# Will this change to a Trainium2 kernel pass its check?

The kernel runs 3 model parts in a row (gte, moonl, ernie) on the 8 cores of one Trainium2 chip. It is written with Tile and Bass and kept as a source tree under src/, which a build step joins into one file. The check builds it, runs it in the instruction-level simulator with the race detector on, and compares the outputs with a reference. The source before the change passes.

## The change

~~~diff
--- a/src/common/sems.py
+++ b/src/common/sems.py
@@ -6,10 +6,10 @@
     "sm", "rd", "dg", "st", "p", "pv", "ls", "nm",
     "nz", "ns", "nc", "nq", "ng", "nl", "nr", "nt", "no",
     "mtd", "op", "gt", "up", "ga", "hd", "dn", "pt", "su",
-    "ro", "mt8", "mtp", "mtc", "lt", "la", "lx", "lz", "ltt", "rk", "rq", "qx", "lp", "kn", "ke", "qo_d", "qo_a", "ko", "rx", "y1", "y3",
+    "ro", "mt8", "mtp", "mtc", "lt", "la", "lx", "lz", "ltt", "rk", "rq", "qx", "lp", "kn", "ke", "qo_d", "qo_a", "ko", "rx", "y1", "fp", "fs",
     "kp", "kev_a", "kev_d", "eq", "er", "erp", "es", "em", "emp", "ew", "ev", "en", "eo", "er2", "er3", "ex", "eg", "eh", "ed", "ef", "ey",
     "rwp", "rw",
-    "hi", "xa", "xx1", "xp1_1", "xp1_2", "xp1_3", "l0", "xk", "xl", "xn", "xr", "xm", "xx2", "xp2_1", "xp2_2", "xp2_3", "l1", "xy", "xo", "xh", "x2A", "xf", "sent",
+    "hi", "xa", "xx1", "xp1_1", "xp1_2", "xp1_3", "l0", "xk", "xl", "xn", "xr", "xm", "xx2", "xp2_1", "xp2_2", "xp2_3", "l1", "xe", "xy", "xo", "xh", "x2A", "xf", "sent",
     "s_mix", "s_x1", "s_part", "s_lat", "s_mmix", "s_h2", "s_mpart", "s_y",
     "done0", "done1", "done2",
 )
--- a/src/ernie/attn.py
+++ b/src/ernie/attn.py
@@ -1,7 +1,7 @@
 from src.common.isa import ACT, ALU, AX, spread
 from src.common.stream import landed
 from src.ernie.config import COLS, NK, SCALE, SEQ, SPLIT
-PARTS = ((3, 0, SPLIT), (4, SPLIT, NK - SPLIT))
+PARTS = ((3, 0, SPLIT), (7, SPLIT, NK - SPLIT))
 def bank(k, part):
     b, _, n = PARTS[part]
     return k.bank.f32(b, COLS * n).rearrange("p (t c) -> p t c", c=COLS)
--- a/src/ernie/plan.py
+++ b/src/ernie/plan.py
@@ -10,7 +10,7 @@
 MLP = stack(W2, W3, ("ewo", (P, 8, 1024), BF), ("ewu", (P, 8, 384), BF))
 PARTNER = stack(moonl.BASE, moonl.ACT["x2"][0], ("x6", (P, 2, 8, 3), BF), ("xoR", (P, 8, 3), F32))
 ACTS = stack(
-    moonl.ACT["x2"][0], moonl.ACT["mact"][0],
+    KEYS["ewg"][0] + 6 * KB, W1,
     ("esq", (P, 2, 8, 3), BF), ("exg", (P, 2, 8, 3), F32), ("ers", (P, 6), F32), ("eh6", (P, 2, 8, 3), BF), ("qk", (P, 10, 6), F32), ("et", (P, 9, 6), F32), ("eq6", (P, 9, 6), BF),
     ("m1", (P, 48), F32), ("m2", (P, 48), F32), ("m3", (48, 1), F32), ("dg", (48, 48), BF), ("pT", (P, 11, 48), BF), ("pn", (P, 48), F32), ("pvn", (P, 48), F32), ("tot", (P, 48), F32),
     ("emix", (P, 48), BF), ("xoS", (P, 8, 3), F32), ("ex2", (P, 8, 3), F32), ("esq2", (P, 8, 3), BF), ("exg2", (P, 8, 3), F32), ("ers2", (P, 3), F32), ("eh2", (P, 8, 3), BF), ("h2A", (P, 8, 24), BF),
--- a/src/ernie/qkv.py
+++ b/src/ernie/qkv.py
@@ -5,7 +5,7 @@
 from src.common.stream import landed
 def act(k):
     act, e, s = k.nc.scalar, k.e, k.s
-    act.wait_ge(s.y3, 1)
+    act.wait_ge(s.fs, 4)
     act.wait_ge(s.xy, GOT)
     act.activation(e.esq[:], e.x6[:], ACT.Square).then_inc(s.nq, 1)
     act.wait_ge(s.ns, 7)
@@ -29,7 +29,7 @@
     pe.matmul(k.bank.f32(2, 54), k.c.swap_f[:], e.qk[:, 0:9].rearrange("p j n -> p (j n)"), start=True, stop=True).then_inc(s.erp, 1)
 def dve(k):
     dve, e, s = k.nc.vector, k.e, k.s
-    dve.wait_ge(s.y3, 1)
+    dve.wait_ge(s.fs, 4)
     dve.wait_ge(s.xy, GOT)
     dve.tensor_tensor(e.exg[:], e.x6[:], spread(cast(col(k, "ernie_g_a"), 3), 1, 2), op=ALU.mult).then_inc(s.ng, 1)
     dve.wait_ge(s.ng, 5)
--- /dev/null
+++ b/src/moonl/first.py
@@ -0,0 +1,36 @@
+from src.common import exchange
+from src.common.exchange import GOT
+from src.common.isa import ALU
+from src.moonl.config import CFG
+def out(k):
+    return k.bank.f32(0, 96).rearrange("p (m s n) -> p s m n", m=8, s=4)
+def pe(k):
+    pe, m, s = k.nc.tensor, k.m, k.s
+    pe.wait_ge(s.hd, 10)
+    for t in range(8):
+        for f, (_, n) in enumerate(CFG.TILES):
+            hid = m.mhid[:n, f].rearrange("p (s n) -> p s n", s=4)[:, :, 0:3]
+            last = pe.matmul(k.bank.f32(0, 96)[:, 12 * t : 12 * t + 12].rearrange("p (s n) -> p s n", s=4), m.mwd[:n, f, t * 128 : (t + 1) * 128], hid,
+                             start=f == 0, stop=f == len(CFG.TILES) - 1)
+    last.then_inc(s.fp, 1)
+def act(k):
+    act, m, s = k.nc.scalar, k.m, k.s
+    act.wait_ge(s.fp, 1)
+    act.copy(m.fpart[:], out(k)[:, 1:4]).then_inc(s.fp, 1)
+def dve(k):
+    dve, m, s = k.nc.vector, k.m, k.s
+    dve.wait_ge(s.fp, 2)
+    dve.tensor_tensor(m.fsum[:], out(k)[:, 0], m.x2[:, :, 0:3], op=ALU.add).then_inc(s.fs, 1)
+    dve.wait_ge(s.xe, 3 * GOT)
+    for j in range(3):
+        dve.wait_ge(s.fs, j + 1)
+        dve.tensor_tensor(k.e.x6[:, 0] if j == 2 else m.fsum[:], m.fsum[:], m.frecv[:, j], op=ALU.add).then_inc(s.fs, 1)
+def pool(k):
+    pool, m, s = k.nc.gpsimd, k.m, k.s
+    pool.wait_ge(s.fp, 2)
+    for x in range(1, 4):
+        exchange.to_die(k, m.frecv[:, x - 1], m.fpart[:, x - 1], x, s.xe, s.sent)
+def pool_on(k):
+    k.nc.gpsimd.wait_ge(k.s.fs, 4)
+    exchange.to_partner(k, k.e.x6[:, 1], k.e.x6[:, 0], k.s.xy, k.s.s_y)
+
--- a/src/moonl/mlp.py
+++ b/src/moonl/mlp.py
@@ -2,6 +2,7 @@
 from src.common.exchange import GOT
 from src.common.isa import ALU
 from src.common.stream import landed
+from src.moonl import first
 from src.moonl.config import CFG
 def pe(k):
     pe, m, s = k.nc.tensor, k.m, k.s
@@ -11,6 +12,7 @@
     pe.wait_ge(s.xx2, 3 * GOT)
     for g in range(4):
         mlp.up_pe(k, CFG, m.h2[:], m.mwg, m.mwu, g, 6)
+    first.pe(k)
     for slot in (1, 2, 3, 0):
         mlp.down_pe(k, CFG, m.mhid, m.mwd, slot, 6)
 def act(k):
@@ -19,22 +21,24 @@
     for g in range(4):
         mlp.up_act(k, CFG, m.mact, g, 6)
     act.preload_act_table_set(norms.TABLES)
+    first.act(k)
     mlp.parts_act(k, CFG, m.mpart, 4, 3)
 def dve(k):
     dve, m, s = k.nc.vector, k.m, k.s
-    x6 = k.e.x6
     for g in range(4):
         mlp.up_dve(k, CFG, m.mact, m.mhid, g, 6)
+    first.dve(k)
+def finish_dve(k):
+    dve, m, s = k.nc.vector, k.m, k.s
     mlp.sum_dve(k, m.x2[:].rearrange("p t n -> p (t n)"), m.mrecv, m.mu[:], (s.xp2_1, s.xp2_2, s.xp2_3), 3)
     dve.wait_ge(s.dn, 8)
-    first = lambda ap: ap.rearrange("p (t n) -> p t n", t=8)[:, :, 0:3]
-    dve.tensor_tensor(x6[:, 0], first(k.bank.f32(4, 512)), first(m.mu[:]), op=ALU.add).then_inc(s.y3, 1)
     dve.tensor_tensor(m.y1T[:].rearrange("p t n -> p (t n)"), k.bank.f32(4, 512), m.mu[:], op=ALU.add).then_inc(s.y1, 1)
 def pool(k):
     s = k.s
+    first.pool(k)
     for x, arrived in ((1, s.xp2_1), (2, s.xp2_2), (3, s.xp2_3)):
         k.nc.gpsimd.wait_ge(s.pt, 3 + x)
         exchange.to_die(k, k.m.mrecv[:, x - 1], k.m.mpart[:, x - 1], x, arrived, s.s_mpart)
-    k.nc.gpsimd.wait_ge(k.s.y3, 1)
-    exchange.to_partner(k, k.e.x6[:, 1], k.e.x6[:, 0], k.s.xy, k.s.s_y)
+        if x == 1:
+            first.pool_on(k)
 
--- a/src/moonl/plan.py
+++ b/src/moonl/plan.py
@@ -15,10 +15,10 @@
 ACT = stack(
     BASE, ACTS_END,
     ("mixR", (64, 8, 128), BF), ("x2", (P, 8, 64), F32), ("xg2", (P, 8, 64), F32), ("rs2", (P, 64), F32), ("h2", (P, 4, 8, 64), BF),
-    ("mact", (P, 2, 512), F32), ("mhid", (P, 6, 256), BF), ("mpart", (P, 3, 512), BF), ("mrecv", (P, 3, 512), BF), ("y1T", (P, 8, 64), BF),
+    ("mact", (P, 2, 512), F32), ("mhid", (P, 6, 256), BF), ("mpart", (P, 3, 512), BF), ("mrecv", (P, 3, 512), BF), ("fpart", (P, 3, 8, 3), F32), ("frecv", (P, 3, 8, 3), F32), ("fsum", (P, 8, 3), F32), ("y1T", (P, 8, 64), BF),
 )
 LATE = {**stack(ACT["xg2"][0], ACT["rs2"][0], ("mu", (P, 512), F32)), **stack(ACT["mact"][0], ACT["mhid"][0], ("mrows", (64, 1024), BF)),
-        **stack(ACT["mpart"][0], ACT["mrecv"][0], ("sq2", (P, 8, 64), BF)), **stack(ACT["mrecv"][0], ACT["y1T"][0], ("mixT", (P, 8, 64), BF))}
+        **stack(ACT["mpart"][0], ACT["mrecv"][0], ("sq2", (P, 8, 64), BF)), **stack(ACT["mrecv"][0], ACT["fpart"][0], ("mixT", (P, 8, 64), BF))}
 ACT_END = ACT["y1T"][0] + 1024
 PLAN = {**KEEP, **MLP, **OUT, **IN, **ATT, **ACT, **LATE}
 
--- a/src/schedule.py
+++ b/src/schedule.py
@@ -76,7 +76,7 @@
     m_rows.pool(k)
     e_oproj.pool(k)
     e_mlp.pool(k)
-    for sem, sends in ((s.s_mpart, 3), (s.s_y, 1), (s.sent, 7)):
+    for sem, sends in ((s.s_mpart, 3), (s.s_y, 1), (s.sent, 10)):
         nc.gpsimd.wait_ge(sem, sends * SENT)
 def pe(k):
     k.pid_pe = k.nc.tensor.partition_id()
@@ -141,6 +141,7 @@
     m_oproj.dve(k)
     m_mlp.dve(k)
     e_qkv.dve(k)
+    m_mlp.finish_dve(k)
     e_attn.dve(k)
     m_rows.dve(k)
     e_oproj.dve(k)
~~~

## Review

The diff moves the ernie ACTS stack base, the attention bank from 4 to 7, and adds an early first-token path. What engine orders does src/schedule.py set around these stages?

~~~text
$ cat -n src/schedule.py | sed -n '1,80p'
1	from types import SimpleNamespace
2	from src.common import arena, attention, consts, params, sems, stream
3	from src.common import exchange, warm
4	from src.common.exchange import FIRST_GOT, SENT
5	from src.ernie import attn as e_attn
6	from src.ernie import keys as e_keys
7	from src.ernie import loads as e_loads
8	from src.ernie import mlp as e_mlp
9	from src.ernie import oproj as e_oproj
10	from src.ernie import plan as e_plan
11	from src.ernie import qkv as e_qkv
12	from src.gte import attn as g_attn
13	from src.gte import loads as g_loads
14	from src.gte import mlp as g_mlp
15	from src.gte import oproj as g_oproj
16	from src.gte import plan as g_plan
17	from src.gte import qkv as g_qkv
18	from src.gte import rows as g_rows
19	from src.gte import turn as g_turn
20	from src.moonl import attn as m_attn
21	from src.moonl import inp as m_inp
22	from src.moonl import lift as m_lift
23	from src.moonl import loads as m_loads
24	from src.moonl import mlp as m_mlp
25	from src.moonl import oproj as m_oproj
26	from src.moonl import plan as m_plan
27	from src.moonl import proj as m_proj
28	from src.moonl import reorder as m_reorder
29	from src.moonl import rows as m_rows
30	def loads(k):
31	    s, gate = k.s, stream.gate
32	    values = e_loads.values(k)
33	    items = g_loads.own(k) + g_loads.up_w(k) + g_loads.down_w(k) + m_loads.queries(k)
34	    items += [gate(s.s_mix, 2 * SENT)] + m_loads.latent(k)
35	    items += [gate(s.s_x1, 3 * SENT)] + m_loads.out_w(k) + m_loads.gate_up_w(k)
36	    items += [gate(s.s_part, 3 * SENT)] + [gate(s.dn, 4)] + e_loads.keys(k)
37	    items += [gate(s.s_lat, 4 * SENT)] + m_loads.down_w(k) + e_loads.small(k) + e_loads.gate_w(k)
38	    items += [gate(s.s_mmix, SENT)] + values
39	    items += [gate(s.s_h2, 3 * SENT)] + e_loads.queries(k)
40	    items += [gate(s.s_mpart, 3 * SENT), gate(s.s_y, SENT)] + e_loads.out_w(k) + e_loads.up_w(k)
41	    return items
42	def sp(k):
43	    nc, s = k.nc, k.s
44	    first = g_loads.inputs(k) + g_loads.out_w(k) + g_loads.gate_w(k)
45	    stream.issue(k, first, window=sems.RING)
46	    k.pid = nc.sync.partition_id()
47	    rest = loads(k)
48	    k.at = stream.places(first + rest)
49	    stream.issue(k, rest, len(first))
50	    for arrived, n, done in ((s.l0, 2, s.done0), (s.l1, 4, s.done1)):
51	        nc.sync.wait_ge(s.rw, n)
52	        nc.sync.wait_ge(arrived, FIRST_GOT)
53	        nc.sync.nop().then_inc(done, 1)
54	def pool(k):
55	    nc, s = k.nc, k.s
56	    consts.pool(k)
57	    g_qkv.pool_zeros(k)
58	    g_turn.pool(k)
59	    g_qkv.pool(k)
60	    exchange.hello(k)
61	    consts.pool_loads(k)
62	    attention.pool(k, k.ga)
63	    g_attn.pool(k)
64	    g_oproj.pool(k)
65	    m_reorder.pool(k)
66	    g_mlp.pool(k)
67	    m_inp.pool(k)
68	    m_proj.pool(k)
69	    m_lift.pool(k)
70	    g_rows.pool(k)
71	    attention.pool(k, k.ma)
72	    e_mlp.clear(k)
73	    m_attn.pool(k)
74	    m_oproj.pool(k)
75	    m_mlp.pool(k)
76	    m_rows.pool(k)
77	    e_oproj.pool(k)
78	    e_mlp.pool(k)
79	    for sem, sends in ((s.s_mpart, 3), (s.s_y, 1), (s.sent, 7)):
80	        nc.gpsimd.wait_ge(sem, sends * SENT)
~~~

Line 40 gates the ewo and up loads on s_mpart and s_y, and line 79 waits for the final sends. What order do the tensor, scalar and vector engines follow in the rest of the file?

~~~text
$ cat -n src/schedule.py | sed -n '80,159p'
80	        nc.gpsimd.wait_ge(sem, sends * SENT)
81	def pe(k):
82	    k.pid_pe = k.nc.tensor.partition_id()
83	    k.nc.tensor.wait_ge(k.s.ones, 1)
84	    warm.keep(k, 6, 7)
85	    g_turn.pe(k)
86	    g_qkv.pe(k)
87	    g_attn.pe(k, k.ga)
88	    g_turn.pe_own(k)
89	    params.pe(k)
90	    g_oproj.pe(k)
91	    g_mlp.pe(k)
92	    m_inp.pe(k)
93	    m_proj.pe(k)
94	    g_rows.pe(k)
95	    e_keys.pe(k)
96	    m_lift.pe(k)
97	    m_attn.pe(k, k.ma)
98	    m_oproj.pe(k)
99	    m_mlp.pe(k)
100	    e_qkv.pe(k)
101	    e_attn.pe(k)
102	    m_rows.pe(k)
103	    e_oproj.pe(k)
104	    e_mlp.pe(k)
105	    e_mlp.finish_pe(k)
106	def act(k):
107	    consts.act_loads(k)
108	    k.nc.scalar.preload_act_table_set("natural_log_exp_and_others")
109	    g_turn.act(k)
110	    g_qkv.act(k)
111	    attention.act(k, k.ga)
112	    g_turn.act_own(k)
113	    g_oproj.act(k)
114	    g_mlp.act(k)
115	    m_inp.act(k)
116	    m_proj.act(k)
117	    e_keys.act(k)
118	    m_lift.act(k)
119	    attention.act(k, k.ma)
120	    m_oproj.act(k)
121	    m_mlp.act(k)
122	    e_qkv.act(k)
123	    e_attn.act(k)
124	    e_oproj.act(k)
125	    e_mlp.act(k)
126	    e_mlp.finish_act(k)
127	def dve(k):
128	    k.pid_dve = k.nc.vector.partition_id()
129	    g_turn.dve(k)
130	    g_qkv.dve(k)
131	    attention.dve(k, k.ga)
132	    params.dve(k)
133	    g_oproj.dve(k)
134	    g_mlp.dve(k)
135	    m_inp.dve(k)
136	    m_proj.dve(k)
137	    g_rows.dve(k)
138	    e_keys.dve(k)
139	    m_lift.dve(k)
140	    attention.dve(k, k.ma)
141	    m_oproj.dve(k)
142	    m_mlp.dve(k)
143	    e_qkv.dve(k)
144	    e_attn.dve(k)
145	    m_rows.dve(k)
146	    e_oproj.dve(k)
147	    e_mlp.dve(k)
148	    e_mlp.finish_dve(k)
149	def run(tc, ins, outs):
150	    nc = tc.nc
151	    k = SimpleNamespace(tc=tc, nc=nc, ins=ins, outs=outs, s=sems.make(tc), bank=arena.Banks(nc), tables=consts.tables(nc))
152	    k.c, k.g, k.m, k.e = (arena.place(nc, p) for p in (consts.PLAN, g_plan.PLAN, m_plan.PLAN, e_plan.PLAN))
153	    s = k.s
154	    k.ga, k.ma = g_attn.describe(k), m_attn.describe(k)
155	    placed = [t[:] for part in (k.c, k.g, k.m, k.e) for t in vars(part).values()] + [k.bank.all[:]]
156	    rows = {s.done0: k.g.land0[:], s.done1: k.m.land1[:]}
157	    done = {(sem, 1): [t] for sem, t in rows.items()} | {(s.done2, 2): [t for t in placed if all(t.tensor.name != r.tensor.name for r in rows.values())]}
158	    with tc.tile_critical(name="layers", done=done):
159	        for program in (sp, pool, pe, act, dve):
~~~

Where does the ernie plan place ACTS, the keys and PARTNER, and which tiles can now share bytes with ACTS?

~~~text
$ cat -n src/ernie/plan.py | sed -n '1,60p'
1	from src.common.arena import END, KB, W0, W1, W2, W3, stack
2	from src.common.isa import BF, F32, P
3	from src.moonl import plan as moonl
4	LATER = moonl.KEEP["latA"][0]
5	KEEP = {**stack(LATER, LATER + 2 * KB, ("h2R", (24, 1024), BF)), **stack(LATER + 2 * KB, LATER + 5 * KB, ("parts", (P, 8, 192), BF)), **stack(LATER + 5 * KB, LATER + 6 * KB, ("x2A", (P, 8, 24), F32))}
6	KEYS = stack(W0, W1, ("kc", (P, 6, 11, 128), BF), ("ewg", (P, 8, 384), BF))
7	CACHE = stack(W3, W3 + 34 * KB, ("kT", (P, 66, 128), BF), ("vc", (P, 6, 11, 128), BF))
8	PROJ = stack(W3 + 34 * KB, END, ("ewq", (P, 8, 1024), BF))
9	SMALL = stack(W2 + 22 * KB + 512, W3, ("ewk", (P, 8, 128), BF), ("ewv", (P, 8, 128), BF), ("ewd", (P, 3, 1024), BF))
10	MLP = stack(W2, W3, ("ewo", (P, 8, 1024), BF), ("ewu", (P, 8, 384), BF))
11	PARTNER = stack(moonl.BASE, moonl.ACT["x2"][0], ("x6", (P, 2, 8, 3), BF), ("xoR", (P, 8, 3), F32))
12	ACTS = stack(
13	    moonl.ACT["x2"][0], moonl.ACT["mact"][0],
14	    ("esq", (P, 2, 8, 3), BF), ("exg", (P, 2, 8, 3), F32), ("ers", (P, 6), F32), ("eh6", (P, 2, 8, 3), BF), ("qk", (P, 10, 6), F32), ("et", (P, 9, 6), F32), ("eq6", (P, 9, 6), BF),
15	    ("m1", (P, 48), F32), ("m2", (P, 48), F32), ("m3", (48, 1), F32), ("dg", (48, 48), BF), ("pT", (P, 11, 48), BF), ("pn", (P, 48), F32), ("pvn", (P, 48), F32), ("tot", (P, 48), F32),
16	    ("emix", (P, 48), BF), ("xoS", (P, 8, 3), F32), ("ex2", (P, 8, 3), F32), ("esq2", (P, 8, 3), BF), ("exg2", (P, 8, 3), F32), ("ers2", (P, 3), F32), ("eh2", (P, 8, 3), BF), ("h2A", (P, 8, 24), BF),
17	    ("eact", (P, 72), F32), ("ehid", (P, 3, 24), BF), ("epart", (P, 192), BF), ("yT", (P, 8, 24), BF),
18	)
19	ROWS = {**stack(moonl.ACT["mhid"][0], moonl.ACT["mpart"][0], ("erows", (24, 1024), BF)), **stack(moonl.ACT["mact"][0] + 2 * KB, moonl.ACT["mhid"][0], ("hrow", (3, 1024), BF))}
20	PLAN = {**KEEP, **KEYS, **CACHE, **PROJ, **SMALL, **MLP, **PARTNER, **ACTS, **ROWS}
~~~

Where does the moonl plan place mwd, mact, mhid, mpart, mrecv and y1T, and what end does each stack have?

~~~text
$ cat -n src/moonl/plan.py | sed -n '1,60p'
1	from src.common.arena import ACTS, ACTS_END, END, KB, LAND, LAND_END, W1, W2, W3, stack
2	from src.common.isa import BF, F32, P
3	KEEP = stack(LAND + 16 * KB, LAND_END, ("land1", (64, 8, 1024), BF), ("latA", (P, 8, 2, 64), BF), ("krA", (96, 8, 64), BF), ("qA", (96, 8, 128), BF))
4	MLP = {**stack(W1, W2, ("mwd", (P, 6, 1024), BF)), **stack(W2, W3, ("mwg", (P, 8, 704), BF), ("mwu", (P, 8, 704), BF))}
5	OUT = stack(W3 + 34 * KB, END, ("mwo", (P, 8, 1024), BF))
6	IN = stack(W3, W3 + 34 * KB, ("wq9", (P, 9, 12, 128), BF), ("wkv", (P, 8, 288), BF), ("lift", (P, 2, 2, 128), BF), ("tab", (64, 2, 16), BF), ("tab8", (64, 2, 8, 16), BF))
7	BASE = ACTS + 1920 + 960 + 1536
8	ATT = stack(
9	    BASE, ACTS_END,
10	    ("msq", (P, 6, 64), BF), ("mxg", (P, 8, 64), F32), ("mrs", (P, 64), F32), ("h", (P, 8, 64), BF), ("csT", (P, 2, 64), BF), ("qn", (P, 8, 64), BF), ("qr", (P, 2, 2, 64), BF),
11	    ("mt", (P, 4, 2, 64), F32), ("kt", (64, 4, 16), F32), ("ss", (64, 1), F32), ("junk", (64, 256), BF), ("lat", (64, 256), BF), ("kr", (64, 32), BF), ("latT", (P, 2, 64), BF),
12	    ("krT", (96, 64), BF), ("latP", (P, 2, 512), BF), ("mq", (P, 2, 512), BF), ("mk", (P, 2, 512), BF), ("mv", (P, 4, 2, 65), BF), ("mpT", (P, 2, 4, 512), BF),
13	    ("mdiag", (P, 8, 128), BF), ("mmx", (P, 8), F32), ("mrc", (P, 2, 4), F32), ("mix", (P, 4, 128), BF),
14	)
15	ACT = stack(
16	    BASE, ACTS_END,
17	    ("mixR", (64, 8, 128), BF), ("x2", (P, 8, 64), F32), ("xg2", (P, 8, 64), F32), ("rs2", (P, 64), F32), ("h2", (P, 4, 8, 64), BF),
18	    ("mact", (P, 2, 512), F32), ("mhid", (P, 6, 256), BF), ("mpart", (P, 3, 512), BF), ("mrecv", (P, 3, 512), BF), ("y1T", (P, 8, 64), BF),
19	)
20	LATE = {**stack(ACT["xg2"][0], ACT["rs2"][0], ("mu", (P, 512), F32)), **stack(ACT["mact"][0], ACT["mhid"][0], ("mrows", (64, 1024), BF)),
21	        **stack(ACT["mpart"][0], ACT["mrecv"][0], ("sq2", (P, 8, 64), BF)), **stack(ACT["mrecv"][0], ACT["y1T"][0], ("mixT", (P, 8, 64), BF))}
22	ACT_END = ACT["y1T"][0] + 1024
23	PLAN = {**KEEP, **MLP, **OUT, **IN, **ATT, **ACT, **LATE}
~~~

In the plans ewg ends KEYS, and ACTS now starts at ewg base plus 6 KB and must end by W1. What are W0, W1, ACTS, ACTS_END and how does stack check its limit?

~~~text
$ cat -n src/common/arena.py | sed -n '1,70p'
1	from types import SimpleNamespace
2	from src.common.isa import BF, F32, P
3	KB = 1024
4	CONST, CONST_END = 16 * KB, 21 * KB
5	LAND, LAND_END = 21 * KB, 58 * KB
6	ACTS, ACTS_END = 58 * KB, 97 * KB
7	W0, W1, W2, W3, END = 97 * KB, 125 * KB, 137 * KB, 171 * KB, 223 * KB + 512
8	BANK = 512
9	def place(nc, plan):
10	    return SimpleNamespace(**{n: nc.alloc_sbuf_tensor_at(n, list(shape), dtype, offset=off) for n, (off, shape, dtype) in plan.items()})
11	def stack(start, end, *items):
12	    plan, at = {}, start
13	    for name, shape, dtype in items:
14	        size = 4 if dtype == F32 else 2
15	        for n in shape[1:]:
16	            size *= n
17	        plan[name] = (at, shape, dtype)
18	        at += (size + 31) // 32 * 32
19	    assert at <= end, (items[0][0], at, end)
20	    return plan
21	class Banks:
22	    def __init__(self, nc):
23	        self.all = nc.alloc_psum_tensor("banks", [P, 8 * BANK], F32)
24	    def f32(self, bank, cols, rows=(0, P), at=0):
25	        return self.all[rows[0]:rows[1], bank * BANK + at : bank * BANK + at + cols]
26	    def bf(self, bank, cols, rows=(0, P), at=0):
27	        return self.all[rows[0]:rows[1], bank * BANK + at // 2 : bank * BANK + (at + cols) // 2].bitcast(BF)
~~~

ACTS sums to 5312 bytes from offset 122368, inside W1 at 128000. The hazards include the reuse of bank 0, bank 4 and bank 7, fpart and frecv over mpT, and the counts of xe, sent and fs. Which waits stand in the moonl mlp code?

~~~text
$ cat -n src/moonl/mlp.py | sed -n '1,45p'
1	from src.common import exchange, mlp, norms
2	from src.common.exchange import GOT
3	from src.common.isa import ALU
4	from src.common.stream import landed
5	from src.moonl.config import CFG
6	def pe(k):
7	    pe, m, s = k.nc.tensor, k.m, k.s
8	    for name in ("mwg", "mwu", "mwd"):
9	        landed(k, pe, name)
10	    pe.wait_ge(s.no, 5)
11	    pe.wait_ge(s.xx2, 3 * GOT)
12	    for g in range(4):
13	        mlp.up_pe(k, CFG, m.h2[:], m.mwg, m.mwu, g, 6)
14	    for slot in (1, 2, 3, 0):
15	        mlp.down_pe(k, CFG, m.mhid, m.mwd, slot, 6)
16	def act(k):
17	    act, m, s = k.nc.scalar, k.m, k.s
18	    act.preload_act_table(CFG.FUNC)
19	    for g in range(4):
20	        mlp.up_act(k, CFG, m.mact, g, 6)
21	    act.preload_act_table_set(norms.TABLES)
22	    mlp.parts_act(k, CFG, m.mpart, 4, 3)
23	def dve(k):
24	    dve, m, s = k.nc.vector, k.m, k.s
25	    x6 = k.e.x6
26	    for g in range(4):
27	        mlp.up_dve(k, CFG, m.mact, m.mhid, g, 6)
28	    mlp.sum_dve(k, m.x2[:].rearrange("p t n -> p (t n)"), m.mrecv, m.mu[:], (s.xp2_1, s.xp2_2, s.xp2_3), 3)
29	    dve.wait_ge(s.dn, 8)
30	    first = lambda ap: ap.rearrange("p (t n) -> p t n", t=8)[:, :, 0:3]
31	    dve.tensor_tensor(x6[:, 0], first(k.bank.f32(4, 512)), first(m.mu[:]), op=ALU.add).then_inc(s.y3, 1)
32	    dve.tensor_tensor(m.y1T[:].rearrange("p t n -> p (t n)"), k.bank.f32(4, 512), m.mu[:], op=ALU.add).then_inc(s.y1, 1)
33	def pool(k):
34	    s = k.s
35	    for x, arrived in ((1, s.xp2_1), (2, s.xp2_2), (3, s.xp2_3)):
36	        k.nc.gpsimd.wait_ge(s.pt, 3 + x)
37	        exchange.to_die(k, k.m.mrecv[:, x - 1], k.m.mpart[:, x - 1], x, arrived, s.s_mpart)
38	    k.nc.gpsimd.wait_ge(k.s.y3, 1)
39	    exchange.to_partner(k, k.e.x6[:, 1], k.e.x6[:, 0], k.s.xy, k.s.s_y)
~~~

Which waits and banks does the ernie qkv stage hold?

~~~text
$ cat -n src/ernie/qkv.py | sed -n '1,75p'
1	from src.common.consts import col
2	from src.common.exchange import GOT
3	from src.common.isa import ACT, ALU, cast, spread
4	from src.common.norms import act_rstd
5	from src.common.stream import landed
6	def act(k):
7	    act, e, s = k.nc.scalar, k.e, k.s
8	    act.wait_ge(s.y3, 1)
9	    act.wait_ge(s.xy, GOT)
10	    act.activation(e.esq[:], e.x6[:], ACT.Square).then_inc(s.nq, 1)
11	    act.wait_ge(s.ns, 7)
12	    act_rstd(k, k.bank.f32(0, 6), 1024, k.c.eps[:, 1:2], 4, e.ers[:])
13	def pe(k):
14	    pe, e, s = k.nc.tensor, k.e, k.s
15	    pe.wait_ge(s.nq, 5)
16	    for t in range(8):
17	        last = pe.matmul(k.bank.f32(0, 6).rearrange("p (s n) -> p s n", s=2), k.c.ones[:], e.esq[:, :, t, :], start=t == 0, stop=t == 7)
18	    last.then_inc(s.ns, 1)
19	    for name in ("ewk", "ewv", "ewq"):
20	        landed(k, pe, name)
21	    pe.wait_ge(s.no, 6)
22	    ps = k.bank.f32(1, 60).rearrange("p (j s n) -> p j s n", j=10, s=2)
23	    for j in range(10):
24	        w, first = ((e.ewq, 128 * j), (e.ewk, 0), (e.ewv, 0))[max(0, j - 7)]
25	        for t in range(8):
26	            last = pe.matmul(ps[:, j], w[:, t, first : first + 128], e.eh6[:, :, t, :], start=t == 0, stop=t == 7)
27	    last.then_inc(s.eq, 1)
28	    pe.wait_ge(s.er, 1)
29	    pe.matmul(k.bank.f32(2, 54), k.c.swap_f[:], e.qk[:, 0:9].rearrange("p j n -> p (j n)"), start=True, stop=True).then_inc(s.erp, 1)
30	def dve(k):
31	    dve, e, s = k.nc.vector, k.e, k.s
32	    dve.wait_ge(s.y3, 1)
33	    dve.wait_ge(s.xy, GOT)
34	    dve.tensor_tensor(e.exg[:], e.x6[:], spread(cast(col(k, "ernie_g_a"), 3), 1, 2), op=ALU.mult).then_inc(s.ng, 1)
35	    dve.wait_ge(s.ng, 5)
36	    dve.wait_ge(s.nr, 5)
37	    dve.tensor_tensor(e.eh6[:], e.exg[:], spread(e.ers[:].rearrange("p (s n) -> p s n", s=2), 2, 8), op=ALU.mult).then_inc(s.no, 1)
38	    dve.wait_ge(s.eq, 1)
39	    dve.tensor_copy(e.qk[:].rearrange("p j n -> p (j n)"), k.bank.f32(1, 60)).then_inc(s.er, 1)
40	    dve.wait_ge(s.er, 1)
41	    dve.tensor_scalar(e.et[:], e.qk[:, 0:9], k.c.ecs[:, 0:1], None, op0=ALU.mult).then_inc(s.er, 1)
42	    dve.wait_ge(s.er, 2)
43	    dve.wait_ge(s.erp, 1)
44	    dve.scalar_tensor_tensor(e.eq6[:].rearrange("p j n -> p (j n)"), k.bank.f32(2, 54), k.c.ecs[:, 1:2], e.et[:].rearrange("p j n -> p (j n)"), op0=ALU.mult, op1=ALU.add).then_inc(s.er, 1)
~~~

Which waits, banks and tiles does the ernie attention stage use for its parts?

~~~text
$ cat -n src/ernie/attn.py | sed -n '1,80p'
1	from src.common.isa import ACT, ALU, AX, spread
2	from src.common.stream import landed
3	from src.ernie.config import COLS, NK, SCALE, SEQ, SPLIT
4	PARTS = ((3, 0, SPLIT), (4, SPLIT, NK - SPLIT))
5	def bank(k, part):
6	    b, _, n = PARTS[part]
7	    return k.bank.f32(b, COLS * n).rearrange("p (t c) -> p t c", c=COLS)
8	def pe(k):
9	    pe, e, s = k.nc.tensor, k.e, k.s
10	    pe.wait_ge(s.er, 3)
11	    pe.wait_ge(s.kev_d, 9)
12	    pe.wait_ge(s.kev_a, 8)
13	    new = k.bank.f32(5, COLS)
14	    for j in range(SEQ):
15	        q = e.eq6[:, 0:8, j]
16	        pe.matmul(new[:, 8 * j : 8 * j + 8], e.eq6[:, 8, j : j + 1].to_broadcast([128, 128]), q, start=j == 0, stop=j == SEQ - 1)
17	    for part, (_, first, n) in enumerate(PARTS):
18	        for t in range(n):
19	            for j in range(SEQ):
20	                last = pe.matmul(bank(k, part)[:, t, 8 * j : 8 * j + 8], e.kT[:, 11 * j + first + t, :], e.eq6[:, 0:8, j], start=t == 0 and j == 0, stop=t == n - 1 and j == SEQ - 1)
21	        last.then_inc(s.es, 1)
22	    pe.wait_ge(s.em, 4)
23	    pe.transpose(k.bank.f32(6, 128, rows=(0, COLS)), e.m1[:], k.c.id_f[:]).then_inc(s.emp, 1)
24	    pe.wait_ge(s.em, 6)
25	    for part, (_, _, n) in enumerate(PARTS):
26	        pe.matmul(bank(k, part), k.c.ones[:COLS, :], spread(e.dg[:], 1, n), start=False, stop=True, skip_group_check=True).then_inc(s.emp, 1)
27	    pe.matmul(new, k.c.ones[:COLS, :], e.dg[:], start=False, stop=True, skip_group_check=True).then_inc(s.emp, 1)
28	    landed(k, pe, "vc")
29	    pe.wait_ge(s.ew, 2)
30	    for t in range(NK):
31	        last = pe.matmul(k.bank.f32(0, COLS), k.c.ones[:], e.pT[:, t, :], start=t == 0, stop=t == NK - 1)
32	    last.then_inc(s.ev, 1)
33	    for j in range(SEQ):
34	        for t in range(NK):
35	            last = pe.matmul(k.bank.f32(1, COLS)[:, 8 * j : 8 * j + 8], e.vc[:, j, t, :], e.pT[:, t, 8 * j : 8 * j + 8], start=t == 0, stop=t == NK - 1)
36	    last.then_inc(s.ev, 1)
37	def act(k):
38	    act, e, s = k.nc.scalar, k.e, k.s
39	    for part, (_, first, n) in enumerate(PARTS):
40	        act.wait_ge(s.emp, 2 + part)
41	        act.activation(e.pT[:, first : first + n, :], bank(k, part), ACT.Exp, scale=SCALE).then_inc(s.ew, 1)
42	    act.wait_ge(s.emp, 4)
43	    act.activation(e.pn[:], k.bank.f32(5, COLS), ACT.Exp, scale=SCALE).then_inc(s.ew, 1)
44	def dve(k):
45	    dve, e, s = k.nc.vector, k.e, k.s
46	    for part, dst in enumerate((e.m1, e.m2)):
47	        dve.wait_ge(s.es, part + 1)
48	        dve.tensor_reduce(dst[:], bank(k, part).rearrange("p t c -> p c t"), axis=AX.X, op=ALU.max).then_inc(s.em, 1)
49	    dve.wait_ge(s.em, 1)
50	    dve.tensor_tensor(e.m1[:], e.m1[:], k.bank.f32(5, COLS), op=ALU.max).then_inc(s.em, 1)
51	    dve.wait_ge(s.em, 3)
52	    dve.tensor_tensor(e.m1[:], e.m1[:], e.m2[:], op=ALU.max).then_inc(s.em, 1)
53	    dve.wait_ge(s.emp, 1)
54	    dve.tensor_reduce(e.m3[:], k.bank.f32(6, 128, rows=(0, COLS)), axis=AX.X, op=ALU.max).then_inc(s.em, 1)
55	    dve.wait_ge(s.em, 5)
56	    dve.tensor_scalar(e.dg[:], k.c.id[:COLS, :COLS], e.m3[:], -1.0, op0=ALU.mult, op1=ALU.mult).then_inc(s.em, 1)
57	    groups = lambda ap: ap.rearrange("p (j g) -> p j g", g=8)
58	    dve.wait_ge(s.ew, 3)
59	    dve.tensor_tensor(groups(e.pvn[:]), groups(e.pn[:]), spread(e.qk[:, 9, :], 2, 8), op=ALU.mult).then_inc(s.en, 1)
60	    dve.wait_ge(s.ev, 1)
61	    dve.tensor_tensor(e.tot[:], k.bank.f32(0, COLS), e.pn[:], op=ALU.add).then_inc(s.en, 1)
62	    dve.wait_ge(s.en, 2)
63	    dve.reciprocal(e.tot[:], e.tot[:]).then_inc(s.en, 1)
64	    dve.wait_ge(s.ev, 2)
65	    dve.tensor_tensor(e.pvn[:], k.bank.f32(1, COLS), e.pvn[:], op=ALU.add).then_inc(s.en, 1)
66	    dve.wait_ge(s.en, 4)
67	    dve.tensor_tensor(e.emix[:], e.pvn[:], e.tot[:], op=ALU.mult).then_inc(s.en, 1)
~~~

Which waits and bank writes do the shared helpers up_pe, up_act, up_dve, down_pe, parts_act and sum_dve hold?

~~~text
$ cat -n src/common/mlp.py | sed -n '1,80p'
1	from src.common.isa import ALU
2	SLOTS = 4
3	def bank(k, cfg, b, g, j):
4	    n = SLOTS * cfg.TOK
5	    return k.bank.f32(b, n, rows=(0, cfg.TILES[cfg.GROUPS[g][0]][1]), at=j * n)
6	def whole(k, cfg, b, g):
7	    return k.bank.f32(b, len(cfg.GROUPS[g]) * SLOTS * cfg.TOK, rows=(0, cfg.TILES[cfg.GROUPS[g][0]][1]))
8	def up_pe(k, cfg, xp, wg, wu, g, g0):
9	    pe, s = k.nc.tensor, k.s
10	    if g >= 2:
11	        pe.wait_ge(s.hd, g0 + g - 1)
12	    for w, b, sem in ((wg, g % 2, s.gt), (wu, 2 + g % 2, s.up)):
13	        for j, f in enumerate(cfg.GROUPS[g]):
14	            first, n = cfg.TILES[f]
15	            out = bank(k, cfg, b, g, j).rearrange("p (s n) -> p s n", s=SLOTS)
16	            for t in range(cfg.KT):
17	                last = pe.matmul(out, w[:, t, first : first + n], xp[:, :, t, :], start=t == 0, stop=t == cfg.KT - 1)
18	        last.then_inc(sem, 1)
19	def up_act(k, cfg, buf, g, g0):
20	    act, s = k.nc.scalar, k.s
21	    src = whole(k, cfg, g % 2, g)
22	    act.wait_ge(s.gt, g0 + g + 1)
23	    if g >= 2:
24	        act.wait_ge(s.hd, g0 + g - 1)
25	    act.activation(buf[: src.shape[0], g % 2, : src.shape[1]], src, cfg.FUNC).then_inc(s.ga, 1)
26	def up_dve(k, cfg, buf, hid, g, g0):
27	    dve, s = k.nc.vector, k.s
28	    src, tiles = whole(k, cfg, 2 + g % 2, g), cfg.GROUPS[g]
29	    dve.wait_ge(s.up, g0 + g + 1)
30	    dve.wait_ge(s.ga, g0 + g + 1)
31	    out = hid[: src.shape[0], tiles[0] : tiles[-1] + 1, :].rearrange("p m n -> p (m n)")
32	    dve.tensor_tensor(out, buf[: src.shape[0], g % 2, : src.shape[1]], src, op=ALU.mult).then_inc(s.hd, 1)
33	def down_pe(k, cfg, hid, wd, slot, g0):
34	    pe, s = k.nc.tensor, k.s
35	    ps = k.bank.f32(4 + slot, cfg.KT * cfg.TOK)
36	    for g, tiles in enumerate(cfg.GROUPS):
37	        if slot == 1:
38	            pe.wait_ge(s.hd, g0 + g + 1)
39	        for f in tiles:
40	            n = cfg.TILES[f][1]
41	            for m in range(cfg.KT):
42	                last = pe.matmul(ps[:, m * cfg.TOK : (m + 1) * cfg.TOK], wd[:n, f, m * 128 : (m + 1) * 128], hid[:n, f, slot * cfg.TOK : (slot + 1) * cfg.TOK],
43	                                 start=f == 0 and m == 0, stop=f == len(cfg.TILES) - 1 and m == cfg.KT - 1)
44	    last.then_inc(s.dn, 1)
45	def parts_act(k, cfg, part, d0, p0):
46	    act, s = k.nc.scalar, k.s
47	    for x in range(1, SLOTS):
48	        act.wait_ge(s.dn, d0 + x)
49	        act.copy(part[:, x - 1], k.bank.f32(4 + x, cfg.KT * cfg.TOK)).then_inc(s.pt, 1)
50	def sum_dve(k, x, recv, u, arrived, u0):
51	    dve, s = k.nc.vector, k.s
52	    for j in range(SLOTS - 1):
53	        dve.wait_ge(arrived[j], 16)
54	        if j:
55	            dve.wait_ge(s.su, u0 + j)
56	        dve.tensor_tensor(u, u if j else x, recv[:, j], op=ALU.add).then_inc(s.su, 1)
57	    dve.wait_ge(s.su, u0 + SLOTS - 1)
~~~

Who reads mixR and x2 in moonl oproj, and which waits come before h2 is sent to the die mates?

~~~text
$ cat -n src/moonl/oproj.py | sed -n '1,80p'
1	from src.common import exchange, warm
2	from src.common.consts import col
3	from src.common.exchange import GOT
4	from src.common.isa import ALU, cast
5	from src.common.norms import rms_act, rms_dve, rms_pe
6	from src.common.stream import landed
7	from src.moonl.inp import x
8	def out(k):
9	    return k.bank.f32(0, 512).rearrange("p (t n) -> p t n", t=8)
10	def pe(k):
11	    pe, m, s = k.nc.tensor, k.m, k.s
12	    landed(k, pe, "mwo")
13	    pe.wait_ge(s.dg, 16)
14	    pe.wait_ge(s.nm, 5)
15	    warm.keep(k, 6, 5)
16	    pe.wait_ge(s.xm, GOT)
17	    for r in range(8):
18	        last = pe.transpose(k.bank.bf(6, 512)[:, 64 * r : 64 * r + 64], m.mixR[:, r, :], k.c.id[:64, :64])
19	    last.then_inc(s.mtd, 1)
20	    warm.keep(k, 2, 5)
21	    pe.wait_ge(s.mtd, 4)
22	    for j in range(8):
23	        for r in range(8):
24	            last = pe.matmul(out(k)[:, j, :], m.mwo[:, r, j * 128 : j * 128 + 128], m.mixT[:, r, :], start=r == 0, stop=r == 7)
25	    last.then_inc(s.op, 1)
26	    warm.keep(k, 4, 5)
27	    rms_pe(k, 2, 1, m.sq2[:], k.bank.f32(1, 64), range(8))
28	    warm.keep(k, 7, 5)
29	def act(k):
30	    m = k.m
31	    k.nc.scalar.wait_ge(k.s.mtd, 3)
32	    k.nc.scalar.copy(m.mixT[:].rearrange("p r n -> p (r n)"), k.bank.bf(6, 512)).then_inc(k.s.mtd, 1)
33	    k.nc.scalar.wait_ge(k.s.rx, 2)
34	    rms_act(k, 2, 1, m.x2[:], m.sq2[:], m.rs2[:], k.bank.f32(1, 64), 8, k.c.eps[:, 1:2])
35	def dve(k):
36	    dve, m, s = k.nc.vector, k.m, k.s
37	    dve.wait_ge(s.op, 2)
38	    for first, last in ((0, 5), (6, 7)):
39	        dve.tensor_tensor(m.x2[:, first : last + 1], out(k)[:, first : last + 1], x(k, first, last), op=ALU.add).then_inc(s.rx, 1)
40	    dve.wait_ge(s.rx, 2)
41	    dve.tensor_tensor(m.xg2[:], m.x2[:], cast(col(k, "moonl_g_m"), 64), op=ALU.mult).then_inc(s.ng, 1)
42	    rms_dve(k, 2, 1, m.xg2[:], m.rs2[:], m.h2[:, 0])
43	def pool(k):
44	    k.nc.gpsimd.wait_ge(k.s.no, 5)
45	    for x in range(1, 4):
46	        exchange.to_die(k, k.m.h2[:, x], k.m.h2[:, 0], x, k.s.xx2, k.s.s_h2)
~~~

Which banks, tiles and waits does moonl rows use after y1T, and does it touch bank 7 or bank 4?

~~~text
$ cat -n src/moonl/rows.py | sed -n '1,60p'
1	from src.common import exchange
2	def pe(k):
3	    pe, m, s = k.nc.tensor, k.m, k.s
4	    pe.wait_ge(s.y1, 1)
5	    for t in range(8):
6	        last = pe.transpose(k.bank.bf(7, 1024, rows=(0, 64))[:, t * 128 : t * 128 + 128], m.y1T[:, t, :], k.c.id[:])
7	    last.then_inc(s.rwp, 1)
8	def dve(k):
9	    dve, m, s = k.nc.vector, k.m, k.s
10	    dve.wait_ge(s.rwp, 2)
11	    dve.tensor_copy(m.mrows[:], k.bank.bf(7, 1024, rows=(0, 64))).then_inc(s.rw, 1)
12	    dve.wait_ge(s.rw, 3)
13	    dve.tensor_copy(m.land1[:, 0, :], m.mrows[:]).then_inc(s.rw, 1)
14	def pool(k):
15	    k.nc.gpsimd.wait_ge(k.s.rw, 3)
16	    exchange.to_first(k, [k.m.land1[:, r, :] for r in range(8)], k.m.mrows[:], k.s.l1)
~~~

Banks 4 and 7: moonl rows line 4 waits y1 and follows e_attn.pe, whose line 29 waits ew 2, so those reads are ordered. The mpT region holds frecv, so which waits order the last attention reads of it before h2 is sent?

~~~text
$ cat -n src/moonl/attn.py | sed -n '1,50p'
1	from types import SimpleNamespace
2	from src.common import attention, exchange
3	from src.common.exchange import SENT
4	from src.moonl.config import BLOCKS, SCALE
5	def describe(k):
6	    nc, m = k.nc, k.m
7	    def bank_m(n):
8	        return k.bank.f32(n % 4, 128 * (n % 4 + 1))
9	    def bank_t(h, b):
10	        return k.bank.f32(4 + b % 2, 512 - 128 * b)
11	    def scores(n):
12	        h, b = divmod(n, 4)
13	        keys = 128 * (b + 1)
14	        nc.tensor.matmul(bank_m(n), m.mq[:, h, 128 * b : keys], m.mk[:, h, 0:keys], start=True, stop=False)
15	        return nc.tensor.matmul(bank_m(n)[:, 128 * b :], k.c.id[:], k.c.mask[:], start=False, stop=True)
16	    def scores_t(h, b):
17	        st = bank_t(h, b)
18	        nc.tensor.matmul(st, m.mk[:, h, 128 * b : 128 * b + 128], m.mq[:, h, 128 * b :], start=True, stop=False)
19	        nc.tensor.matmul(st[:, 0:128], k.c.mask[:], k.c.id[:], start=False, stop=False)
20	        diag = m.mdiag[:, 4 * h + b : 4 * h + 4].rearrange("p n q -> p (n q)")
21	        return nc.tensor.matmul(st, k.c.ones[:], diag, start=False, stop=True)
22	    def bank_v(h):
23	        return k.bank.f32(6 + h, 260).rearrange("p (b d) -> p b d", d=65)
24	    def weights(h, b):
25	        n = 512 - 128 * b
26	        return [(m.mpT[:, h, b, :n], slice(0, n))]
27	    def values(h, b):
28	        for qb in range(b, BLOCKS):
29	            last = nc.tensor.matmul(bank_v(h)[:, qb], m.mpT[:, h, b, 128 * (qb - b) : 128 * (qb - b) + 128], m.mv[:, b, h, :], start=b == 0 and qb == 0, stop=b == BLOCKS - 1)
30	        return last
31	    def normal(h):
32	        return m.mix[:, :, 64 * h : 64 * h + 64], bank_v(h)[:, :, 0:64], bank_v(h)[:, :, 64], m.mrc[:, h]
33	    return SimpleNamespace(tiles=((0, 1, 2, 3), (4, 5, 6, 7)), t=4, slots=4, m0=8, t0=15, h0=3, scores=scores, scores_t=scores_t, values=values, bank_m=bank_m, bank_t=bank_t,
34	                           weights=weights, scale=SCALE, mx=m.mmx, diag=m.mdiag, normal=normal)
35	def pe(k, a):
36	    pe, s = k.nc.tensor, k.s
37	    pe.wait_ge(s.ke, 2)
38	    pe.wait_ge(s.ko, 2)
39	    pe.wait_ge(s.qo_d, 1)
40	    pe.wait_ge(s.qo_a, 1)
41	    pe.wait_ge(s.vv, 4)
42	    pe.wait_ge(s.ones, 5)
43	    attention.pe(k, a)
44	def pool(k):
45	    m = k.m
46	    k.nc.gpsimd.wait_ge(k.s.s_lat, 4 * SENT)
47	    k.nc.gpsimd.wait_ge(k.s.nm, 5)
48	    exchange.to_all(k, m.mixR[:], m.mix[:], k.s.xm, k.s.s_mmix, "rearrange", "R (S i) b n -> S (b i) R n", i=16)
~~~

Does the changed kernel pass the check?

## Verdict

1. The change computes three tokens early in bank 0, sends F32 parts to the die mates, defers the full sum past e_qkv.dve, moves ernie ACTS and moves attention part 1 to bank 7.
2. ACTS held x2 to mact, so the e_qkv tiles would now overwrite x2 before sum_dve reads it late. It starts at 99328+16896+6144=122368 and takes 5312 bytes, ending at 127680, below W1 (128000). ewg ends at 122368.
3. Bank 0: first.pe waits hd 10, so the gate reads are done. Scalar copies (fp 2), vector reads (fs), and qkv writes bank 0 after nq 5, which follows fs 4.
4. Bank 4 stays unwritten until y1, awaited by m_rows.pe before e_oproj. Bank 7: scalar part copies precede esq, hence nq 5 and er 3; m_rows.pe follows ew 2 and em 6.
5. frecv (87904 to 88192) overlaps mpT. Mates send after xx2, which includes this core's h2, sent after attention.
6. Waits: fpart goes out before the pt waits of m_mlp.pool, pool_on follows pt 4, PE raises dn 8, which finish_dve awaits, before e_attn.pe; no cycle.
7. ewo and ewu take the first 22 KB from W2 and still wait for s_mpart, after the up matmuls. The weightiest risk, bank 7, is ordered.

Forecast: passes.

## The check

~~~text
tile_stack_gte_moonl_ernie.py: 44 modules, 1752 lines
Relative error of output 0 in the simulator: 3.685e-03
Relative error of output 1 in the simulator: 6.470e-03
Relative error of output 2 in the simulator: 8.091e-03
1 passed
~~~

## What the pass rests on

The check passed, with relative errors 3.685e-03, 6.470e-03 and 8.091e-03, so the forecast held. The change moved finish_dve behind e_qkv.dve while slot 0 stays in bank 4. Does safety rest on bank 7 for the second attention part, and what is reported if that part returns to bank 4?

Bank 7 for the second part in PARTS keeps ernie attention away from bank 4. Bank 4 holds the slot 0 down product until finish_dve adds it into y1T, and finish_dve now stands behind e_qkv.dve on the vector engine. Before its score matmuls e_attn.pe itself waits for er 3, kev_d and kev_a; er 3 is raised in e_qkv.dve before finish_dve starts. With the part back in bank 4, the tensor engine can write the bank with no wait for the y1 read, likely a PsumBankConflict.

~~~diff
--- a/src/ernie/attn.py
+++ b/src/ernie/attn.py
@@ -1,7 +1,7 @@
 from src.common.isa import ACT, ALU, AX, spread
 from src.common.stream import landed
 from src.ernie.config import COLS, NK, SCALE, SEQ, SPLIT
-PARTS = ((3, 0, SPLIT), (7, SPLIT, NK - SPLIT))
+PARTS = ((3, 0, SPLIT), (4, SPLIT, NK - SPLIT))
 def bank(k, part):
     b, _, n = PARTS[part]
     return k.bank.f32(b, COLS * n).rearrange("p (t c) -> p t c", c=COLS)
~~~

The race detector should name the e_attn.pe score matmul at src/ernie/attn.py line 20 against the vector read of bank 4 for y1T in finish_dve of src/moonl/mlp.py.

~~~text
tile_stack_gte_moonl_ernie.py: 44 modules, 1752 lines
E   concourse.bass_interp.WorkerRaceCondition: Worker process crashed during simulation: 1 (exit code 1), 2 (exit code 1), 3 (exit code 1), 4 (exit code 1), 5 (exit code 1), 7 (exit code 1), 8 (exit code 1)
E   Worker 1 raised bass_rust.PsumBankConflict: PSUM bank conflict (core 0): DVE READ(banks) and the earlier PE WRITE(banks) both use PSUM bank 4, partitions 0-31, and nothing orders them: the earlier instruction is PE instruction #1428 and engine DVE is only synchronized with PE instructions through #1356. Two engines may not access one 2048-byte PSUM bank within the same 32-partition quadrant at the same time, reads included and whether or not their bytes overlap (here partitions 0-127 on PE and 0-127 on DVE): the bank is one single-ported RAM per partition and the hardware does not arbitrate. On trn2 the NEFF runs to completion and NRT reports TRAINIUM_NC_ERROR_TYPE_PSUM_COLLISION (NRT_EXEC_COMPLETED_WITH_ERR, code 1004), a colliding read can return corrupted data and a colliding Activation or DVE write is mostly dropped; measured for every pairing of a PE write, an Activation read or write and a DVE read or write in one block, clean across quadrants and across banks. Order the two with a semaphore wait, or put them on different banks. (neuron-cc's scheduler fences such pairs, in 
E   Prior Instruction I-8400 :  PE Matmult out=[dt.float32@banks_set+2280:[[4096, 128], [1, 8]]] in=[dt.bfloat16@timed_kernel/eq6_234_set+5:[[54, 128], [6, 8]], dt.bfloat16@timed_kernel/kT_218_set+8320:[[8448, 128], [1, 128]]] start_tensor_calc=False stop_tensor_calc=True tile_size=(128, 128) tile_position=(0, 0)  update:S[es]++1 layer=timed_kernel
E   Current Instruction I-9220 : DVE TensorTensor wait:S[dn]>=8 out=[dt.bfloat16@timed_kernel/y1T_208_set:[[512, 128], [1, 512]]] in=[dt.float32@banks_set+2048:[[4096, 128], [1, 512]], dt.float32@timed_kernel/mu_209_set:[[512, 128], [1, 512]]] op=AluOpType.add  update:S[y1]++1 layer=timed_kernel
E   Prior WRITE AP: PhysicalAccessPattern(ap=[[4096, 128], [1, 8]], offset=2280, dtype=dt.float32, dynamic_ap_info=None, memref='banks', memsetref='banks_set', shape_register=None, bass_ap=None)
E   Current READ AP: PhysicalAccessPattern(ap=[[4096, 128], [1, 512]], offset=2048, dtype=dt.float32, dynamic_ap_info=None, memref='banks', memsetref='banks_set', shape_register=None, bass_ap=None)
E   Prior Instruction Traceback:
E     File "test_sim_stack_gte_moonl_ernie.py", line 1161, in test_tile_stack_gte_moonl_ernie
E       _rtest()
E     File "test_sim_stack_gte_moonl_ernie.py", line 867, in test_tile_stack_gte_moonl_ernie
E       _ret = tile_stack_gte_moonl_ernie_kernel(tc, ins, outs)
E     File "src/main.py:6, in tile_stack_gte_moonl_ernie_kernel
E       schedule__run(tc, ins, outs)
E     File "src/schedule.py:161, in schedule__run
E       program(k)
E     File "src/schedule.py:101, in schedule__pe
E       ernie_attn__pe(k)
E     File "src/ernie/attn.py:20, in ernie_attn__pe
E       last = pe.matmul(ernie_attn__bank(k, part)[:, t, 8 * j : 8 * j + 8], e.kT[:, 11 * j + first + t, :], e.eq6[:, 0:8, j], start=t == 0 and j == 0, stop=t == n - 1 and j == ernie_config__SEQ - 1)
E   Current Instruction Traceback:
E     File "test_sim_stack_gte_moonl_ernie.py", line 1161, in test_tile_stack_gte_moonl_ernie
E       _rtest()
E     File "test_sim_stack_gte_moonl_ernie.py", line 867, in test_tile_stack_gte_moonl_ernie
E       _ret = tile_stack_gte_moonl_ernie_kernel(tc, ins, outs)
E     File "src/main.py:6, in tile_stack_gte_moonl_ernie_kernel
E       schedule__run(tc, ins, outs)
E     File "src/schedule.py:161, in schedule__run
E       program(k)
E     File "src/schedule.py:144, in schedule__dve
E       moonl_mlp__finish_dve(k)
E     File "src/moonl/mlp.py:35, in moonl_mlp__finish_dve
E       dve.tensor_tensor(m.y1T[:].rearrange("p t n -> p (t n)"), k.bank.f32(4, 512), m.mu[:], op=common_isa__ALU.add).then_inc(s.y1, 1)
E   (The other workers' errors are in this exception's `raised`, and on stderr.)
1 failed
~~~

## Why

In src/schedule.py the change puts m_mlp.finish_dve after e_qkv.dve, so the vector engine's read of bank 4 for y1T follows the increments that bring er to 3. In src/ernie/attn.py the waits of e_attn.pe before its scores are er 3, kev_d and kev_a, and none orders the scores after that read. With only the second score part returned to bank 4, the run failed with PsumBankConflict between the matmul at line 20 and the y1T read. The runs do not isolate the moved ACTS stack or the fs, fp and xe waits. In these runs, bank 4 shared with the late y1T read failed, while the late read with the second score part in bank 7 passed, as did the source before the change, with bank 4 shared and the read ahead of e_qkv.dve.

Read before the verdict: src/schedule.py:1-80, src/schedule.py:80-159, src/ernie/plan.py:1-60, src/moonl/plan.py:1-60, src/common/arena.py:1-70, src/moonl/mlp.py:1-45, src/ernie/qkv.py:1-75, src/ernie/attn.py:1-80, src/common/mlp.py:1-80, src/moonl/oproj.py:1-80, src/moonl/rows.py:1-60, src/moonl/attn.py:1-50.
